# Will this change to a Trainium2 kernel pass its check?

The kernel runs 3 model parts in a row (fastc, vitl, phimoe) on the 8 cores of one Trainium2 chip. It is written with Tile and Bass and kept as a source tree under src/, which a build step joins into one file. The check builds it, runs it in the instruction-level simulator with the race detector on, and compares the outputs with a reference. The source before the change passes.

## The change

~~~diff
--- a/src/fastc/conv.py
+++ b/src/fastc/conv.py
@@ -62,10 +62,10 @@
         keep_warm(m, 7)
         for g in range(GROUPS):
             turner.flip(xn_block(g), 4, xn[g])
+            keep_warm(m, 2 if g else 4, 4)
             hT = turner.scaled(f.hT[:, g, :, :], 4, lambda k: f.cols("g_c", k), lambda k: f.cols("b_c", k), alone=g == 0)
             made = gates = gated(m, f, g, hT)
-        tanh = act.now()
-        done.at(tanh, f.gate)
+        done.at(act.now(), f.gate, m.arena.pairs[0])
         keep_warm(m, 2)
         pe.wait(made, zero)
         conved = []
@@ -80,15 +80,16 @@
         keep_warm(m, 4)
         def turned_dw(g):
             turner.flip(xn_block(g), 4, xn[g])
+            keep_warm(m, 2, 3)
             return turner.scaled(f.hT[:, g, :, :], 4, lambda k: f.cols("g_dw", k), lambda k: f.cols("b_dw", k), ACT.Silu)
         done.at(pe.now(), f.u)
-        done.at(gates, f.gate, f.u)
+        done.at(gates, f.gate, f.u, m.arena.pairs[1])
         pe.wait(xn[1])
         project(m, f, done, "b_pw2", f.pw2, turned_dw, range(4))
         done.at(pe.now(), f.hT)
         stay_warm(m, 7)
         done.pe = [f.mix_got, m.const.ident, m.const.pick, f.rows, f.late.rows, f.pw1, f.diag, f.pw2, *m.arena.pairs[0:3]]
-        done.act = [f.late.cols, m.arena.pairs[0]]
-        done.dve = [f.x, *s.own(), *s.xn, f.late.cols, f.mask, m.arena.pairs[1]]
+        done.act = [f.late.cols]
+        done.dve = [f.x, *s.own(), *s.xn, f.late.cols, f.mask]
         done.pool = [s.rstd, s.mv, m.const.half, f.u]
 
--- a/src/fastc/ffn.py
+++ b/src/fastc/ffn.py
@@ -2,7 +2,7 @@
 from src.common.engines import Banks, section
 from src.common.names import ACT, ALU
 from src.common.norms import Turner, in_turn
-from src.common.warm import stay_warm
+from src.common.warm import keep_warm
 from src.fastc.config import GROUPS, HIDDEN, ROWS
 TILES = 6
 def add_bias(m, out, rows, r, n):
@@ -33,6 +33,7 @@
         for g in range(GROUPS):
             turner.flip(lambda k: s.xn[g][0:ROWS, 128 * k : 128 * k + 128], 4)
             done.at(pe.now(), s.xn[g])
+            keep_warm(m, 2 if g else 5, 3)
             hT = turner.scaled(f.hT[:, g, :, :], 4, lambda k: f.cols("g_" + tag, k), lambda k: f.cols("b_" + tag, k), alone=g == 0)
             if g == 0:
                 meanwhile.emit()
--- a/src/fastc/qkv.py
+++ b/src/fastc/qkv.py
@@ -3,6 +3,7 @@
 from src.common.exchange import swap
 from src.common.names import ACT, ALU
 from src.common.norms import Turner, in_turn
+from src.common.warm import keep_warm
 from src.fastc.config import GROUPS, HALO, OWN, OWN_ROWS, ROWS
 from src.fastc.ffn import add_bias
 HALF = OWN // 2
@@ -36,12 +37,13 @@
             sent[g, i] = dve.did(nc.vector.tensor_tensor(out, by_head(f.straight[:, i, :]), by_head(f.turned[:, i, :]), ALU.add))
         for g in range(GROUPS):
             turner.flip(lambda k: s.xn[g][0:ROWS, 128 * k : 128 * k + 128], 4)
+            keep_warm(m, 2 if g else 5, 3)
             hT = turner.scaled(f.hT[:, g, :, :], 4, lambda k: f.cols("g_a", k), lambda k: f.cols("b_a", k), alone=g == 0)
             project(g, 0, hT)
             project(g, 1, hT)
             rotate(g, 0)
             rotate(g, 1)
-        done.pe = [*s.xn, f.late.rows, m.const.ident, f.hT, f.wqk, f.rot, f.raw, *m.arena.pairs[0:2]]
+        done.pe = [*s.xn, f.late.rows, m.const.ident, m.const.pick, f.hT, f.wqk, f.rot, f.raw, *m.arena.pairs[0:2]]
         done.act = [f.raw, f.late.cols, m.arena.pairs[0]]
         done.dve = [f.late.cols, f.trigT, f.raw, f.straight, f.turned, f.qk, m.arena.pairs[1]]
 def values(m, f):
~~~

## Review

The diff adds keep_warm calls in src/fastc/conv.py, src/fastc/ffn.py and src/fastc/qkv.py, and drops the stay_warm import from src/fastc/ffn.py. Where are keep_warm and stay_warm defined, imported and called over the whole of src/, and does src/fastc/ffn.py still use stay_warm?

~~~text
$ grep -rnE 'keep_warm|stay_warm|const\.pick|\bpick\b' src
src/vitl/mlp.py:5:from src.common.warm import keep_warm
src/vitl/mlp.py:33:        keep_warm(m, 11)
src/vitl/mlp.py:38:        keep_warm(m, 3)
src/vitl/mlp.py:39:        done.pe = [v.mix_got, m.const.ident, m.const.pick, v.b_o, v.mixT, v.wo, *s.xn, m.arena.pairs[0], m.arena.pairs[2], m.arena.pairs[3]]
src/vitl/fold.py:33:        done.pe = [v.raw, v.ba16, v.bv, m.const.pick, m.arena.pairs[1]]
src/vitl/fold.py:47:    dve.wait(pe.did(nc.tensor.matmul(ps, lhsT=m.const.pick[0:1, 0, 0:1], rhs=v.bv[:, :], start=False, stop=True)))
src/vitl/enter.py:4:from src.common.warm import keep_warm, stay_warm
src/vitl/enter.py:36:        keep_warm(m, 4)
src/vitl/enter.py:39:        stay_warm(m, 11, dve.now())
src/vitl/enter.py:40:        done.pe = [v.c_all[0], v.folded, m.const.ident, m.const.pick, m.arena.pairs[0], m.arena.pairs[1]]
src/vitl/enter.py:61:        done.pe = [v.c_all[1], v.c, v.folded, v.bv2, m.const.pick, *m.arena.pairs]
src/vitl/attend.py:5:from src.common.warm import stay_warm
src/vitl/attend.py:29:        stay_warm(m, 8, a.pair_free[0])
src/vitl/attend.py:31:        done.pe = [v.qT, v.kT, v.V, v.top, m.const.minus, m.const.ident, m.const.pick, *v.PT, *m.arena.pairs]
src/common/warm.py:2:    pick = m.const.pick[:, :, :].rearrange("p j c -> p (j c)")
src/common/warm.py:3:    return m.nc.tensor.matmul(out, lhsT=m.const.ident[:, :], rhs=pick[:, 0:512], start=True, stop=True)
src/common/warm.py:4:def stay_warm(m, n, free=None):
src/common/warm.py:6:    keep_warm(m, n - 1)
src/common/warm.py:8:def keep_warm(m, n, bank=0):
src/common/consts.py:8:        self.pick = at("pick", [128, 4, WIDE], BF16, offset + 512)
src/common/consts.py:16:        pool.wait(pool.did(g.memset(self.pick[:, :, :], 0.0)))
src/common/consts.py:17:        pool.did(g.affine_select(out=self.pick[:, :, :], in_=self.pick[:, :, :], compare_op=ALU.not_equal, fill=1.0, base=0,
src/common/consts.py:22:        return [self.ident, self.minus, self.pick, self.half]
src/common/consts.py:24:    return m.nc.tensor.matmul(out, lhsT=m.const.pick[:, j, 0:n], rhs=rows, start=first, stop=last)
src/fastc/start.py:4:from src.common.warm import keep_warm
src/fastc/start.py:54:        keep_warm(m, 11)
src/fastc/start.py:59:        done.pe = [m.const.ident, m.const.pick, m.arena.pairs[0]]
src/fastc/final.py:4:from src.common.warm import keep_warm
src/fastc/final.py:20:        keep_warm(m, 9 if g else 1)
src/fastc/final.py:27:        done.pe = [f.norm.xn[g], m.const.ident, m.const.pick, m.arena.pairs[0], m.arena.pairs[3]]
src/fastc/conv.py:5:from src.common.warm import keep_warm, stay_warm
src/fastc/conv.py:62:        keep_warm(m, 7)
src/fastc/conv.py:69:        keep_warm(m, 2)
src/fastc/conv.py:80:        keep_warm(m, 4)
src/fastc/conv.py:89:        stay_warm(m, 7)
src/fastc/conv.py:90:        done.pe = [f.mix_got, m.const.ident, m.const.pick, f.rows, f.late.rows, f.pw1, f.diag, f.pw2, *m.arena.pairs[0:3]]
src/fastc/ffn.py:5:from src.common.warm import stay_warm
src/fastc/ffn.py:53:        done.pe += [up, *down, f.rows, columns.rows, m.const.ident, m.const.pick, f.hid, m.arena.pairs[2]]
src/fastc/attend.py:4:from src.common.warm import keep_warm, stay_warm
src/fastc/attend.py:35:        keep_warm(m, 13)
(43 lines in all)
~~~

The result showed both definitions in src/common/warm.py and an import of stay_warm at src/fastc/ffn.py:5 with no call in that file. It also placed keep_warm with a third parameter, bank, at line 8, to which the diff passes 3 or 4. Following that definition: what does keep_warm write, and does it wait or count anything?

~~~text
$ cat -n src/common/warm.py | sed -n '1,20p'
1	def idle_matmul(m, out):
2	    pick = m.const.pick[:, :, :].rearrange("p j c -> p (j c)")
3	    return m.nc.tensor.matmul(out, lhsT=m.const.ident[:, :], rhs=pick[:, 0:512], start=True, stop=True)
4	def stay_warm(m, n, free=None):
5	    m.pe.wait(free)
6	    keep_warm(m, n - 1)
7	    m.pe.did(idle_matmul(m, m.arena.bank(0)))
8	def keep_warm(m, n, bank=0):
9	    for _ in range(n):
10	        idle_matmul(m, m.arena.bank(bank))
~~~

The lines showed that keep_warm issues matmuls with start and stop true into m.arena.bank(bank), with no wait and no count. The hazard is thus a write into PSUM bank 3 or 4 that nothing orders behind its readers. From the hunk of src/fastc/conv.py: which waits stand before the keep_warm places, and who reads pairs[0], pairs[1] and pairs[2] there?

~~~text
$ cat -n src/fastc/conv.py | sed -n '1,80p'
1	from src.common.consts import add_row
2	from src.common.engines import section
3	from src.common.names import ACT, ALU
4	from src.common.norms import Turner, in_turn
5	from src.common.warm import keep_warm, stay_warm
6	from src.fastc.config import EPS, GROUPS, HALO, ROWS, TAPS, WINDOW
7	from src.fastc.ffn import add_bias
8	def project(m, f, done, key, w, hT, order):
9	    nc, pe, dve, made = m.nc, m.pe, m.dve, []
10	    for g in range(GROUPS):
11	        add_row(m, m.arena.bank(4 + g)[0:ROWS, :], *f.row(key), ROWS)
12	    for g in range(GROUPS):
13	        ps, ticks = m.arena.bank(4 + g)[0:ROWS, :], hT(g)
14	        for n, k in enumerate(order):
15	            pe.wait(ticks[k])
16	            last = nc.tensor.matmul(ps, lhsT=f.hT[:, g, k, :], rhs=w[:, k, :], start=False, stop=n == 3)
17	        made.append(pe.did(last))
18	    def add(g):
19	        dve.wait(made[g])
20	        t = dve.did(nc.vector.tensor_tensor(f.x[:, g, :], m.arena.bank(4 + g)[0:ROWS, :], f.x[:, g, :], ALU.add))
21	        if key == "b_pw2":
22	            done.at(t, m.arena.pairs[2])
23	        return f.x[:, g, :], t
24	    out = f.norm.norm_both(m, [lambda: add(0), lambda: add(1)], EPS)
25	    for g in range(GROUPS if key == "b_pw2" else 0):
26	        done.at(out[g], f.norm.xn[g])
27	    return out
28	def gated(m, f, g, hT):
29	    nc, pe, act, dve = m.nc, m.pe, m.act, m.dve
30	    (rows, at), first = f.row("b_pw1"), f.late.at["b_pw1"]
31	    for bank, half in ((g, 1), (2 + g, 0)):
32	        for t in range(4):
33	            ps, c = m.arena.bank(bank)[:, t * ROWS : (t + 1) * ROWS], 512 * half + 128 * t
34	            for n, k in enumerate(in_turn(4, g == 0)):
35	                pe.wait(hT[k])
36	                nc.tensor.matmul(ps, lhsT=f.pw1[:, k, c : c + 128], rhs=f.hT[:, g, k, :], start=n == 0, stop=False)
37	            last = add_bias(m, ps, f.late.rows, first + 4 * half + t, ROWS)
38	        ready = pe.did(last)
39	        src = m.arena.bank(bank)[:, 0 : 4 * ROWS].rearrange("p (k t) -> p k t", t=ROWS)
40	        if half:
41	            act.wait(ready)
42	            gate = act.did(nc.scalar.activation(out=f.gate[:, g, :, :], in_=src, func=ACT.Tanh, scale=0.5))
43	        else:
44	            dve.wait(ready, gate)
45	            c = HALO + g * ROWS
46	            made = dve.did(nc.vector.scalar_tensor_tensor(f.u[:, :, c : c + ROWS], f.gate[:, g, :, :], 1.0, src, ALU.add, ALU.mult))
47	    dve.wait(made)
48	    c = WINDOW if g else HALO
49	    return dve.did(nc.vector.tensor_scalar(f.u[:, :, c : c + HALO], f.u[:, :, c : c + HALO], f.mask[:, g : g + 1], None, ALU.mult))
50	def conv(m, f):
51	    nc, pe, act, dve, pool, s = m.nc, m.pe, m.act, m.dve, m.pool, f.norm
52	    xn_block = lambda g: lambda k: s.xn[g][0:ROWS, 128 * k : 128 * k + 128]
53	    with section(m, "conv") as done:
54	        turner = Turner(m, done, f.hT, ROWS)
55	        for c in (slice(0, HALO), slice(HALO + WINDOW, 224)):
56	            zero = pool.did(nc.gpsimd.memset(f.u[:, :, c], 0.0))
57	        def turned_mix(g):
58	            turner.flip(lambda k: f.mix_got[:, g, 128 * k : 128 * k + 128], 4)
59	            return turner.plain(f.hT[:, g, :, :], 4)
60	        xn = project(m, f, done, "b_o", f.wo, turned_mix, in_turn(4))
61	        done.at(pe.now(), f.wo)
62	        keep_warm(m, 7)
63	        for g in range(GROUPS):
64	            turner.flip(xn_block(g), 4, xn[g])
65	            hT = turner.scaled(f.hT[:, g, :, :], 4, lambda k: f.cols("g_c", k), lambda k: f.cols("b_c", k), alone=g == 0)
66	            made = gates = gated(m, f, g, hT)
67	        tanh = act.now()
68	        done.at(tanh, f.gate)
69	        keep_warm(m, 2)
70	        pe.wait(made, zero)
71	        conved = []
72	        for g in range(GROUPS):
73	            for t in range(4):
74	                ps = m.arena.bank(4 + g)[:, t * 128 : t * 128 + 128]
75	                for j in range(TAPS):
76	                    c = g * ROWS + j
77	                    last = nc.tensor.matmul(ps, lhsT=f.u[:, t, c : c + 128], rhs=f.diag[:, t, j, :], start=j == 0, stop=j == TAPS - 1)
78	            conved.append((m.arena.bank(4 + g)[0:ROWS, :], pe.did(last)))
79	        xn = s.norm_both(m, [lambda: conved[0], lambda: conved[1]], EPS)
80	        keep_warm(m, 4)
~~~

The hunk of src/fastc/qkv.py puts such writes into bank 3 between turner.flip and turner.scaled. Which banks do the projection and rotation of src/fastc/qkv.py use, who reads them, and which wait precedes the next write?

~~~text
$ cat -n src/fastc/qkv.py | sed -n '1,75p'
1	from src.common.consts import add_row
2	from src.common.engines import section
3	from src.common.exchange import swap
4	from src.common.names import ACT, ALU
5	from src.common.norms import Turner, in_turn
6	from src.fastc.config import GROUPS, HALO, OWN, OWN_ROWS, ROWS
7	from src.fastc.ffn import add_bias
8	HALF = OWN // 2
9	def queries_keys(m, f):
10	    nc, pe, act, dve, s = m.nc, m.pe, m.act, m.dve, f.norm
11	    first = f.late.n - 8
12	    with section(m, "queries_keys") as done:
13	        turner, raw_in, rot_in, sent = Turner(m, done, f.hT, ROWS), {}, {}, {}
14	        def project(g, i, hT):
15	            pe.wait(raw_in.get((g - 1, i)))
16	            for a in range(4):
17	                ps = m.arena.bank(i)[:, a * HALF : (a + 1) * HALF]
18	                for n, k in enumerate(in_turn(4, g == 0)):
19	                    pe.wait(hT[k])
20	                    nc.tensor.matmul(ps, lhsT=f.wqk[:, k, 4 * i + a, :, :].rearrange("p c e -> p (c e)"), rhs=f.hT[:, g, k, OWN_ROWS[g]], start=n == 0, stop=False)
21	                last = add_bias(m, ps, f.late.rows, first + 4 * i + a, HALF)
22	            act.wait(pe.did(last), rot_in.get((g - 1, i)))
23	            raw_in[g, i] = act.did(nc.scalar.copy(out=f.raw[:, i, :], in_=m.arena.bank(i)[:, 0 : 4 * HALF]))
24	        def rotate(g, i):
25	            ps, heads = m.arena.bank(2 + i)[:, 0 : 4 * HALF], [128, 4, HALF]
26	            pe.wait(raw_in[g, i], rot_in.get((g - 1, i)))
27	            turned = pe.did(nc.tensor.matmul(ps, lhsT=f.rot[:, :], rhs=f.raw[:, i, :], start=True, stop=True))
28	            cos, sin = (f.trigT[:, c, HALF * g : HALF * g + HALF].unsqueeze(1).to_broadcast(heads) for c in range(2))
29	            by_head = lambda t: t.rearrange("p (a t) -> p a t", a=4)
30	            dve.wait(raw_in[g, i])
31	            straight = dve.did(nc.vector.tensor_tensor(by_head(f.straight[:, i, :]), by_head(f.raw[:, i, :]), cos, ALU.mult))
32	            dve.wait(turned)
33	            rot_in[g, i] = dve.did(nc.vector.tensor_tensor(by_head(f.turned[:, i, :]), by_head(ps), sin, ALU.mult))
34	            dve.wait(straight, rot_in[g, i])
35	            out = f.qk[:, 4 * i : 4 * i + 4, HALF * g : HALF * g + HALF]
36	            sent[g, i] = dve.did(nc.vector.tensor_tensor(out, by_head(f.straight[:, i, :]), by_head(f.turned[:, i, :]), ALU.add))
37	        for g in range(GROUPS):
38	            turner.flip(lambda k: s.xn[g][0:ROWS, 128 * k : 128 * k + 128], 4)
39	            hT = turner.scaled(f.hT[:, g, :, :], 4, lambda k: f.cols("g_a", k), lambda k: f.cols("b_a", k), alone=g == 0)
40	            project(g, 0, hT)
41	            project(g, 1, hT)
42	            rotate(g, 0)
43	            rotate(g, 1)
44	        done.pe = [*s.xn, f.late.rows, m.const.ident, f.hT, f.wqk, f.rot, f.raw, *m.arena.pairs[0:2]]
45	        done.act = [f.raw, f.late.cols, m.arena.pairs[0]]
46	        done.dve = [f.late.cols, f.trigT, f.raw, f.straight, f.turned, f.qk, m.arena.pairs[1]]
47	def values(m, f):
48	    nc, pe, act = m.nc, m.pe, m.act
49	    with section(m, "values") as done:
50	        for g in range(GROUPS):
51	            ps = m.arena.bank(4 + g)[0:HALF, :]
52	            add_row(m, ps, *f.row("b_v"), HALF)
53	            for k in range(4):
54	                last = nc.tensor.matmul(ps, lhsT=f.hT[:, g, k, OWN_ROWS[g]], rhs=f.wv[:, k, :], start=False, stop=k == 3)
55	            act.wait(pe.did(last))
56	            act.did(nc.scalar.copy(out=f.v[g][:, :, :].rearrange("p s c -> p (s c)"), in_=ps))
57	        act.did(nc.scalar.activation(out=f.rinv[:, 1:2], in_=m.const.half[0:84, 0:1], func=ACT.Exp))
58	        done.pe = [m.const.pick, f.rows, f.hT, f.wv, m.arena.pairs[2]]
59	        done.act = [*f.v, f.rinv, m.const.half, m.arena.pairs[2]]
60	def to_heads(f):
61	    return (swap(f.qT[0:64, HALO : HALO + 1280].rearrange("p (r t) -> p r t", t=OWN), f.qk[0:64, :, :], "R p S t -> S p R t"),
62	            swap(f.kT[0:64, :].rearrange("p (r t) -> p r t", t=OWN), f.qk[64:128, :, :], "R p S t -> S p R t"))
63	def values_to_heads(f):
64	    return (swap(f.V[0:HALF, 0:8, 0:64], f.v[0][:, :, :], "R p S c -> S p R c"),
65	            swap(f.V[HALF:128, 0:8, 0:64], f.v[1][0:48, :, :], "R p S c -> S p R c"),
66	            swap(f.V[:, 8:10, 0:64], f.v[1][48:HALF, :, :], "R (j p) S c -> S (R p) j c", p=16))
~~~

Lines 24-33 of src/fastc/qkv.py showed rotate(0, 1) writing bank 3 and DVE reading it as rot_in[0, 1], which PE waits for at line 26 in rotate(1, 1). The new keep_warm stands ahead of that. In conv.py gated(0) leaves DVE reading bank 2. Which code defines Turner, in_turn, section, wait, did, at and bank, so that the waits inside flip can be read?

~~~text
$ grep -rnE 'class |def (flip|scaled|plain|wait|did|now|at|bank|section|norm_both|in_turn)\b' src/common
src/common/arena.py:4:class Arena:
src/common/arena.py:10:    def at(self, name, shape, dtype, offset):
src/common/arena.py:16:    def bank(self, i):
src/common/engines.py:2:class Line:
src/common/engines.py:5:    def did(self, ins):
src/common/engines.py:9:    def wait(self, *ticks):
src/common/engines.py:17:    def now(self):
src/common/engines.py:19:class Done:
src/common/engines.py:22:    def at(self, tick, *tensors):
src/common/engines.py:26:def section(m, name):
src/common/engines.py:42:class Banks:
src/common/stream.py:9:class Stream:
src/common/machine.py:7:class Machine:
src/common/consts.py:3:class Consts:
src/common/columns.py:2:class Columns:
src/common/attention.py:4:class Attention:
src/common/exchange.py:5:class Opened:
src/common/norms.py:2:class Norm:
src/common/norms.py:31:    def norm_both(self, m, made, eps):
src/common/norms.py:41:def in_turn(tiles, alone=False):
src/common/norms.py:44:class Turner:
src/common/norms.py:47:    def flip(self, src, tiles, xn=None):
src/common/norms.py:59:    def plain(self, out, tiles, cols=None):
src/common/norms.py:68:    def scaled(self, out, tiles, gain, bias, func=ACT.Identity, alone=False):
~~~

The grep placed Turner, flip, plain and scaled in src/common/norms.py:44-68, and Line, Done and section in src/common/engines.py. Which PSUM pair does flip write, which waits does it put on PE, and which engine and order drain it, so that PE's second flip might or might not imply that DVE has finished rotate(0, 1) or gated(0)?

~~~text
$ cat -n src/common/norms.py | sed -n '28,95p'
28	    def norm(self, m, g, x, eps, ready):
29	        self.part(m, g, 0, x, ready)
30	        return self.apply(m, g, x, eps)
31	    def norm_both(self, m, made, eps):
32	        x0, t = made[0]()
33	        self.part(m, 0, 0, x0, t)
34	        root = self.measure(m, 0, eps)
35	        x1, t1 = made[1]()
36	        first = self.apply(m, 0, x0, eps, root)
37	        self.part(m, 1, 0, x1, t1)
38	        return [first, self.apply(m, 1, x1, eps)]
39	    def own(self):
40	        return [self.stats, self.mv, self.rstd]
41	def in_turn(tiles, alone=False):
42	    half = tiles // 2
43	    return list(range(tiles)) if alone else [k for j in range(half) for k in (half + j, j)]
44	class Turner:
45	    def __init__(self, m, done, home, rows, p=None):
46	        self.m, self.done, self.home, self.rows, self.p, self.free = m, done, home, rows, p or slice(0, rows), [None, None]
47	    def flip(self, src, tiles, xn=None):
48	        m, half, ticks = self.m, tiles // 2, []
49	        for i in range(2):
50	            m.pe.wait(xn, self.free[i])
51	            for j in range(half):
52	                to = m.arena.bank16(6 + i)[:, j * self.rows : (j + 1) * self.rows]
53	                t = m.nc.tensor.transpose(to, src(i * half + j), m.const.ident[self.p, self.p])
54	            ticks.append(m.pe.did(t))
55	        self.flipped = ticks
56	        return ticks
57	    def _bank(self, i, half):
58	        return self.m.arena.bank16(6 + i)[:, 0 : half * self.rows].rearrange("p (k t) -> p k t", t=self.rows)
59	    def plain(self, out, tiles, cols=None):
60	        m, half, ticks, cols = self.m, tiles // 2, [], cols or slice(0, self.rows)
61	        for i, line in enumerate((m.act, m.dve)):
62	            line.wait(self.flipped[i])
63	            src, dst = self._bank(i, half)[:, :, cols], out[:, i * half : (i + 1) * half, :]
64	            self.free[i] = line.did(m.nc.scalar.copy(out=dst, in_=src) if i == 0 else m.nc.vector.tensor_copy(out=dst, in_=src))
65	            ticks += [self.free[i]] * half
66	            self.done.at(self.free[i], m.arena.pairs[3], self.home)
67	        return ticks
68	    def scaled(self, out, tiles, gain, bias, func=ACT.Identity, alone=False):
69	        m, half, ticks = self.m, tiles // 2, []
70	        for i in range(2):
71	            by_act = i == 0 or alone or func != ACT.Identity
72	            line = m.act if by_act else m.dve
73	            line.wait(self.flipped[i])
74	            for j in range(half):
75	                k, src = i * half + j, self._bank(i, half)[:, j, :]
76	                if by_act:
77	                    t = m.nc.scalar.activation(out=out[:, k, :], in_=src, func=func, scale=gain(k), bias=bias(k))
78	                else:
79	                    t = m.nc.vector.tensor_scalar(out[:, k, :], src, gain(k), bias(k), ALU.mult, ALU.add)
80	                ticks.append(line.did(t))
81	            self.free[i] = ticks[-1]
82	            self.done.at(ticks[-1], m.arena.pairs[3], self.home)
83	        self.done.at(self.flipped[1], m.arena.pairs[3])
84	        return ticks
~~~

The earlier grep placed Line.wait, Line.did, Done and section in src/common/engines.py:2-42, and the diff edits done lists in conv.py and qkv.py and done.at in conv.py. How do wait and did count, and what does done.at record for a tensor that is in no list?

~~~text
$ cat -n src/common/engines.py | sed -n '1,60p'
1	from contextlib import contextmanager
2	class Line:
3	    def __init__(self, sem, engine):
4	        self.engine, self.sem, self.n, self.seen = engine, sem, 0, {}
5	    def did(self, ins):
6	        ins.then_inc(self.sem, 1)
7	        self.n += 1
8	        return self, self.n
9	    def wait(self, *ticks):
10	        for tick in ticks:
11	            if tick is None:
12	                continue
13	            line, n = tick
14	            if self.seen.get(line, 0) < n:
15	                self.engine.wait_ge(line.sem, n)
16	                self.seen[line] = n
17	    def now(self):
18	        return self, self.n
19	class Done:
20	    def __init__(self):
21	        self.pe, self.act, self.dve, self.pool, self.more = [], [], [], [], {}
22	    def at(self, tick, *tensors):
23	        line, n = tick
24	        self.more.setdefault((line.sem, n), []).extend(tensors)
25	@contextmanager
26	def section(m, name):
27	    lines = {"pe": m.pe, "act": m.act, "dve": m.dve, "pool": m.pool}
28	    for line in lines.values():
29	        line.n, line.seen = 0, {}
30	    done, table = Done(), {}
31	    with m.tc.tile_critical(name=name, done=table):
32	        yield done
33	        for key, line in lines.items():
34	            tensors = getattr(done, key)
35	            assert line.n > 0 or not tensors, (name, key)
36	            if line.n:
37	                table.setdefault((line.sem, line.n), []).extend(whole(t) for t in tensors)
38	        for key, tensors in done.more.items():
39	            table.setdefault(key, []).extend(whole(t) for t in tensors)
40	def whole(t):
41	    return t[(slice(None),) * len(t.shape)]
42	class Banks:
43	    def __init__(self, m, banks):
44	        self.m, self.banks, self.turn, self.free = m, banks, 0, {}
45	    def take(self):
46	        b = self.banks[self.turn % len(self.banks)]
47	        self.turn += 1
48	        self.m.pe.wait(self.free.get(b))
49	        return b
50	    def give(self, b, tick):
51	        self.free[b] = tick
~~~

The earlier grep placed Arena and its bank method in src/common/arena.py:4-16, and the diff passes banks 3 and 4 and pairs[0], pairs[1]. How does bank(i) map to pairs, and how large is a bank?

~~~text
$ cat -n src/common/arena.py | sed -n '1,40p'
1	from src.common.names import BF16, F32
2	SLAB_BYTES = 212_000
3	BANK = 512
4	class Arena:
5	    def __init__(self, nc):
6	        self.nc = nc
7	        self.base = (nc.sbuf_base + 31) // 32 * 32
8	        self.slab = nc.alloc_sbuf_tensor("slab", [128, SLAB_BYTES // 4], F32)
9	        self.pairs = [nc.alloc_psum_tensor(f"banks{2 * i}{2 * i + 1}", [128, 2, BANK], F32) for i in range(4)]
10	    def at(self, name, shape, dtype, offset):
11	        size = 4 if dtype == F32 else 2
12	        for n in shape[1:]:
13	            size *= n
14	        assert offset % 32 == 0 and offset + size <= SLAB_BYTES, (name, offset, size)
15	        return self.nc.alloc_sbuf_tensor_at(name, shape, dtype, offset=self.base + offset)
16	    def bank(self, i):
17	        return self.pairs[i // 2][:, i % 2, :]
18	    def bank16(self, i):
19	        return self.bank(i).bitcast(BF16)
~~~

The hunk of src/fastc/ffn.py puts keep_warm with count 5 then 2 and bank 3 after each flip, and the grep showed that its done.pe line 53 names pairs[2]. Which banks do the up and down products of src/fastc/ffn.py use, which engine reads bank 3, and does PE wait for that reader before the new idle matmuls?

~~~text
$ cat -n src/fastc/ffn.py | sed -n '1,60p'
1	from src.common.consts import add_row
2	from src.common.engines import Banks, section
3	from src.common.names import ACT, ALU
4	from src.common.norms import Turner, in_turn
5	from src.common.warm import stay_warm
6	from src.fastc.config import GROUPS, HIDDEN, ROWS
7	TILES = 6
8	def add_bias(m, out, rows, r, n):
9	    return m.nc.tensor.matmul(out, lhsT=rows[:, :], rhs=m.const.ident[:, r : r + 1].to_broadcast([128, n]), start=False, stop=True)
10	def up_group(m, f, g, up, columns, key, hT, banks):
11	    nc, pe, act, ticks = m.nc, m.pe, m.act, []
12	    for first in range(0, 16, TILES):
13	        b, n = banks.take(), min(TILES, 16 - first)
14	        for t in range(first, first + n):
15	            ps = m.arena.bank(b)[:, (t - first) * ROWS : (t - first + 1) * ROWS]
16	            for i, k in enumerate(in_turn(4, g == 0)):
17	                pe.wait(hT[k])
18	                nc.tensor.matmul(ps, lhsT=up[:, k, t * 128 : (t + 1) * 128], rhs=f.hT[:, g, k, :], start=i == 0, stop=False)
19	            last = add_bias(m, ps, columns.rows, columns.at[key] + t, ROWS)
20	        act.wait(pe.did(last))
21	        src, out = m.arena.bank(b)[:, 0 : n * ROWS], f.hid[:, g, first : first + n, :].rearrange("p k t -> p (k t)")
22	        t = act.did(nc.scalar.activation(out=out, in_=src, func=ACT.Silu))
23	        banks.give(b, t)
24	        ticks += [t] * n
25	    return ticks
26	def ffn(m, f, x, tag, up, down, meanwhile, tail, now=(0, 1)):
27	    nc, pe, act, s = m.nc, m.pe, m.act, f.norm
28	    rows, columns = 16 // len(down), f.early if tag == "f1" else f.late
29	    row, at = f.row("b_" + tag + "down")
30	    with section(m, "ffn_" + tag) as done:
31	        meanwhile.before()
32	        turner, banks, hid = Turner(m, done, f.hT, ROWS), Banks(m, (0, 1, 2, 3)), []
33	        for g in range(GROUPS):
34	            turner.flip(lambda k: s.xn[g][0:ROWS, 128 * k : 128 * k + 128], 4)
35	            done.at(pe.now(), s.xn[g])
36	            hT = turner.scaled(f.hT[:, g, :, :], 4, lambda k: f.cols("g_" + tag, k), lambda k: f.cols("b_" + tag, k), alone=g == 0)
37	            if g == 0:
38	                meanwhile.emit()
39	            hid.append(up_group(m, f, g, up, columns, f"b_{tag}up", hT, banks))
40	        meanwhile.later(hid[1][0])
41	        done.at(pe.now(), f.hT, m.arena.pairs[0], m.arena.pairs[1])
42	        done.at(act.now(), m.arena.pairs[0], m.arena.pairs[1])
43	        for g in range(GROUPS):
44	            ps = m.arena.bank(4 + g)[0:ROWS, :]
45	            add_row(m, ps, row, at, ROWS)
46	            for k in range(16):
47	                pe.wait(hid[g][k])
48	                last = nc.tensor.matmul(ps, lhsT=f.hid[:, g, k, :], rhs=down[k // rows][:, k % rows, :], start=False, stop=k == 15)
49	            made = pe.did(last)
50	            if g in now:
51	                join(m, f, done, x, g, made, tail)
52	        meanwhile.end()
53	        done.pe += [up, *down, f.rows, columns.rows, m.const.ident, m.const.pick, f.hid, m.arena.pairs[2]]
54	        done.act += [columns.cols, f.hid]
55	        done.dve += [f.x, *s.own(), columns.cols]
56	        done.pool += [s.rstd, s.mv, m.const.half]
57	        meanwhile.last(done)
58	def join(m, f, done, x, g, made, tail):
59	    m.dve.wait(made)
60	    t = m.dve.did(m.nc.vector.scalar_tensor_tensor(f.x[:, g, :], m.arena.bank(4 + g)[0:ROWS, :], 0.5, x[:, g, :], ALU.mult, ALU.add))
~~~

In qkv.py flip(1) waits only for free from scaled(0), on ACT; rotate(0, 1)'s DVE read of bank 3 stays unordered: a firing hazard. In conv.py made (line 70) guards bank 3; bank 4 follows xn[0]. In ffn.py banks go 0, 1, 2, then 3, 0, 1. From meanwhile.before and meanwhile.emit there: which hooks exist, and do their lines touch banks?

~~~text
$ grep -rnE 'def (before|emit|later|end|last)\b|meanwhile|class .*:|arena\.bank\(|queries_keys\(|OWN =|OWN,|HALF =|OWN_ROWS =|ROWS =' src/fastc
src/fastc/config.py:2:OWN, HALO = 160, 4
src/fastc/config.py:5:OWN_ROWS = (slice(HALO, ROWS), slice(0, ROWS - HALO))
src/fastc/start.py:5:from src.fastc.config import EPS, GROUPS, HALO, OWN, ROWS, TAPS
src/fastc/start.py:10:    for queue, out, first, n in ((q, f.xin[HALO:ROWS, 0, :], pid * OWN, 80), (nc.scalar, f.xin[0:80, 1, :], p * OWN + 80, 80),
src/fastc/start.py:11:                                 (q, f.xin[0:HALO, 0, :], ((pid + 7) & 7) * OWN + (OWN - HALO), HALO), (nc.scalar, f.xin[80:ROWS, 1, :], ((p + 1) & 7) * OWN, HALO)):
src/fastc/start.py:55:        pe.did(nc.tensor.matmul(m.arena.bank(0)[:, 0:128], lhsT=m.const.ident[:, :], rhs=m.const.ident[:, :], start=True, stop=True))
src/fastc/start.py:63:class Meanwhile:
src/fastc/start.py:66:    def before(self):
src/fastc/start.py:71:    def emit(self):
src/fastc/start.py:84:    def later(self, tick):
src/fastc/start.py:91:    def end(self):
src/fastc/start.py:102:    def last(self, done):
src/fastc/state.py:4:from src.fastc.config import BCAST, BROW, COLS, DIAG, GROUPS, HALO, HT, MASK, MIX, NORM, OWN, ROWS, S, TAPS, TRIG, WINDOW, X
src/fastc/state.py:8:class Fastc:
src/fastc/conv.py:11:        add_row(m, m.arena.bank(4 + g)[0:ROWS, :], *f.row(key), ROWS)
src/fastc/conv.py:13:        ps, ticks = m.arena.bank(4 + g)[0:ROWS, :], hT(g)
src/fastc/conv.py:20:        t = dve.did(nc.vector.tensor_tensor(f.x[:, g, :], m.arena.bank(4 + g)[0:ROWS, :], f.x[:, g, :], ALU.add))
src/fastc/conv.py:33:            ps, c = m.arena.bank(bank)[:, t * ROWS : (t + 1) * ROWS], 512 * half + 128 * t
src/fastc/conv.py:39:        src = m.arena.bank(bank)[:, 0 : 4 * ROWS].rearrange("p (k t) -> p k t", t=ROWS)
src/fastc/conv.py:74:                ps = m.arena.bank(4 + g)[:, t * 128 : t * 128 + 128]
src/fastc/conv.py:78:            conved.append((m.arena.bank(4 + g)[0:ROWS, :], pe.did(last)))
src/fastc/ffn.py:15:            ps = m.arena.bank(b)[:, (t - first) * ROWS : (t - first + 1) * ROWS]
src/fastc/ffn.py:21:        src, out = m.arena.bank(b)[:, 0 : n * ROWS], f.hid[:, g, first : first + n, :].rearrange("p k t -> p (k t)")
src/fastc/ffn.py:26:def ffn(m, f, x, tag, up, down, meanwhile, tail, now=(0, 1)):
src/fastc/ffn.py:31:        meanwhile.before()
src/fastc/ffn.py:38:                meanwhile.emit()
src/fastc/ffn.py:40:        meanwhile.later(hid[1][0])
src/fastc/ffn.py:44:            ps = m.arena.bank(4 + g)[0:ROWS, :]
src/fastc/ffn.py:52:        meanwhile.end()
src/fastc/ffn.py:57:        meanwhile.last(done)
src/fastc/ffn.py:60:    t = m.dve.did(m.nc.vector.scalar_tensor_tensor(f.x[:, g, :], m.arena.bank(4 + g)[0:ROWS, :], 0.5, x[:, g, :], ALU.mult, ALU.add))
src/fastc/attend.py:5:from src.fastc.config import GROUPS, HALO, OWN, ROWS, WINDOW
src/fastc/qkv.py:6:from src.fastc.config import GROUPS, HALO, OWN, OWN_ROWS, ROWS
src/fastc/qkv.py:8:HALF = OWN // 2
src/fastc/qkv.py:9:def queries_keys(m, f):
src/fastc/qkv.py:17:                ps = m.arena.bank(i)[:, a * HALF : (a + 1) * HALF]
src/fastc/qkv.py:23:            raw_in[g, i] = act.did(nc.scalar.copy(out=f.raw[:, i, :], in_=m.arena.bank(i)[:, 0 : 4 * HALF]))
src/fastc/qkv.py:25:            ps, heads = m.arena.bank(2 + i)[:, 0 : 4 * HALF], [128, 4, HALF]
src/fastc/qkv.py:51:            ps = m.arena.bank(4 + g)[0:HALF, :]
~~~

The grep placed the hooks in class Meanwhile, src/fastc/start.py:63-102, and OWN = 160 in src/fastc/config.py:2, so HALF is 80 and rotate reads columns 0 to 320 of bank 3, inside the 512 that the idle matmul writes. Do the hooks of Meanwhile touch PSUM bank 3 or add PE work around the idle matmuls of src/fastc/ffn.py?

~~~text
$ cat -n src/fastc/start.py | sed -n '48,107p'
48	        load_rest(m, f, done, stream)
49	    with section(m, "constants") as done:
50	        f.norm.clear(m)
51	        m.const.make(m)
52	        done.pool = [*m.const.all(), f.norm.mv]
53	    with section(m, "first_norm") as done:
54	        keep_warm(m, 11)
55	        pe.did(nc.tensor.matmul(m.arena.bank(0)[:, 0:128], lhsT=m.const.ident[:, :], rhs=m.const.ident[:, :], start=True, stop=True))
56	        act.did(nc.scalar.activation(out=f.rinv[:, 0:1], in_=m.const.half[0:ROWS, 0:1], func=ACT.Silu))
57	        for g, t in enumerate(f.norm.norm_both(m, [lambda g=g: (f.xin[:, g, :], None) for g in range(GROUPS)], EPS)):
58	            done.at(t, f.norm.xn[g])
59	        done.pe = [m.const.ident, m.const.pick, m.arena.pairs[0]]
60	        done.act = [m.const.half, f.rinv]
61	        done.dve = [f.xin, *f.norm.own()]
62	        done.pool = [m.const.half, f.norm.mv, f.norm.rstd]
63	class Meanwhile:
64	    def __init__(self, m, f):
65	        self.m, self.f = m, f
66	    def before(self):
67	        m, f = self.m, self.f
68	        ticks = [c.turn(m, bank, scaled) for c, bank, scaled in ((f.early, 5, ()), (f.taps, 4, (("taps", 0, 36, 0.5),)))]
69	        m.act.wait(ticks[0])
70	        m.dve.wait(ticks[1])
71	    def emit(self):
72	        m, f, nc, dve = self.m, self.f, self.m.nc, self.m.dve
73	        for k in range(4):
74	            for j in range(TAPS):
75	                dve.did(nc.vector.tensor_scalar(f.diag[:, k, j, :], m.const.ident[:, :], f.taps("taps", 4 * j + k), None, ALU.mult))
76	        zero = [dve.did(nc.vector.memset(t, 0.0)) for t in (f.rot[:, :], f.qT[:, :], f.kT[:, :])][-1]
77	        dve.wait(zero)
78	        dve.did(nc.vector.memset(f.kT[64:65, :], 1.0))
79	        dve.did(nc.vector.memset(f.V[:, :, 64:65], 1.0))
80	        for a in (0, 64):
81	            dve.did(nc.vector.tensor_copy(out=f.rot[a : a + 32, a + 32 : a + 64], in_=m.const.ident[a : a + 32, a : a + 32]))
82	            dve.did(nc.vector.tensor_copy(out=f.rot[a + 32 : a + 64, a : a + 32], in_=m.const.minus[a + 32 : a + 64, a + 32 : a + 64]))
83	        self.made = dve.now()
84	    def later(self, tick):
85	        m, f, nc, act = self.m, self.f, self.m.nc, self.m.act
86	        for j in range(2):
87	            for g in range(2):
88	                self.trig = act.did(nc.scalar.copy(out=f.trig[:, j, g, :, :], in_=f.angles[:, j, g, :].unsqueeze(1).to_broadcast([80, 4, 32])))
89	        for c, w in enumerate((f.wq, f.wk)):
90	            act.did(nc.scalar.copy(out=f.wqk[:, :, :, c, :], in_=w[:, :, :].rearrange("p k (h c) -> p k h c", c=64)))
91	    def end(self):
92	        m, f, nc, pe, act = self.m, self.f, self.m.nc, self.m.pe, self.m.act
93	        f.late.turn(m, 0, line=act)
94	        pe.wait(self.trig)
95	        for j in range(2):
96	            ps = m.arena.bank16(1)[:, j * OWN : (j + 1) * OWN]
97	            for g in range(2):
98	                last = nc.tensor.transpose(ps[:, g * 80 : g * 80 + 80], f.trig[:, j, g, :, :].rearrange("p c n -> p (c n)"), m.const.ident[0:80, 0:80])
99	        act.wait(pe.did(last))
100	        act.did(nc.scalar.copy(out=f.trigT[:, :, :].rearrange("p j t -> p (j t)"), in_=m.arena.bank16(1)[:, 0 : 2 * OWN]))
101	        pe.wait(act.now())
102	    def last(self, done):
103	        f, m = self.f, self.m
104	        done.pe += [f.taps.rows, f.late.rows, f.trig]
105	        done.act += [f.trig, f.angles, f.wqk, f.wq, f.wk, f.late.cols, f.trigT, m.arena.pairs[0]]
106	        done.at(self.made, f.diag, f.taps.cols, m.const.ident, m.const.minus, f.rot, f.qT, f.kT, f.V)
~~~

The hooks printed name banks 4 and 5 in before, banks 0 and 1 in end and none in emit, so bank 3 of ffn.py stays free of them. One side is open: conv.py passes xn[g] to flip, and bank 4 was read by add(0) of project. From norm_both in src/common/norms.py: does the tick of apply follow the read in add(0)?

~~~text
$ cat -n src/common/norms.py | sed -n '1,31p'
1	from src.common.names import ACT, ALU, BF16, F32
2	class Norm:
3	    def __init__(self, m, name, rows, groups, width, offset, first=0):
4	        self.rows, self.groups, self.width, self.p = rows, groups, width, slice(first, first + rows)
5	        self.parts = max(1, width // 512)
6	        at = m.arena.at
7	        self.stats = at(name + "_stats", [128, groups, self.parts, 6], F32, offset)
8	        offset += (groups * self.parts * 24 + 31) // 32 * 32
9	        self.mv = at(name + "_mv", [128, groups, 2], F32, offset)
10	        self.rstd = at(name + "_rstd", [128, groups], F32, offset + 32)
11	        self.xn = [at(f"{name}_xn{g}", [128, width], BF16, offset + 64 + 2 * width * g) for g in range(groups)]
12	    def clear(self, m):
13	        return m.pool.did(m.nc.gpsimd.memset(self.mv[:, :, :], 1.0))
14	    def part(self, m, g, c, x, ready):
15	        m.dve.wait(ready)
16	        self.last = m.dve.did(m.nc.vector.bn_stats(out=self.stats[self.p, g, c, :], in_=x))
17	    def measure(self, m, g, eps):
18	        nc, dve, pool, p = m.nc, m.dve, m.pool, self.p
19	        dve.wait(self.last)
20	        dve.wait(dve.did(nc.vector.bn_aggr(out=self.mv[p, g, :], in_=self.stats[p, g, :, :])))
21	        pool.wait(dve.did(nc.vector.tensor_scalar(self.mv[p, g, 1:2], self.mv[p, g, 1:2], eps, None, ALU.add)))
22	        return pool.did(nc.gpsimd.tensor_tensor(self.rstd[:, g : g + 1], self.mv[:, g, 1:2], m.const.half[:, 0:1], ALU.pow))
23	    def rows_of(self, g):
24	        return self.mv[self.p, g, 0:1], self.rstd[self.p, g : g + 1]
25	    def apply(self, m, g, x, eps, root=None):
26	        m.dve.wait(root or self.measure(m, g, eps))
27	        return m.dve.did(m.nc.vector.tensor_scalar(self.xn[g][self.p, :], x, *self.rows_of(g), ALU.subtract, ALU.mult))
28	    def norm(self, m, g, x, eps, ready):
29	        self.part(m, g, 0, x, ready)
30	        return self.apply(m, g, x, eps)
31	    def norm_both(self, m, made, eps):
~~~

Lines 25-38 of norms.py showed apply(0) as a DVE instruction after the add(0) read, so the wait on xn[0] closes bank 4 in conv.py. The hazard left firing is bank 3 in qkv.py. No line that was read shows how Tile treats the moved release entries. Does the check report a race between the PE write and the DVE read of bank 3?

## Verdict

1. The change adds idle matmuls, which warm.py:8-10 issues without wait or count into all 512 columns of a bank, and moves releases of pairs[0] and pairs[1].
2. ffn.py: line 32 hands out banks 0, 1, 2 in group 0 and 3, 0, 1 in group 1; the bank 3 idle matmuls precede its first use on PE, and the Meanwhile hooks (start.py:63-106) name no bank 3. Closed.
3. conv.py bank 4: flip waits for xn[0], the apply tick (norms.py:25-38), on DVE after add(0). Closed. Bank 3: its DVE reader in gated(1) precedes made, awaited at line 70. Closed.
4. Releases in conv.py: act.now() follows the last tanh, and gates follows the DVE reads of pairs[1]; PE keeps pairs[0:3] to its end. Tile's handling was not read, so this stays open, weighed low.
5. qkv.py: rotate(0, 1) writes bank 3, and DVE reads columns 0 to 320 at line 33 (HALF = 160 // 2, 4 * 80). Before, PE overwrote bank 3 only in rotate(1, 1), after the wait on rot_in[0, 1] at line 26. Now keep_warm(m, 2, 3) for g = 1 comes right after flip, whose waits are free ticks of scaled(0), on ACT because alone is true. PE's other earlier waits, hT and raw_in, are ACT ticks too. Nothing orders the overwrite behind the DVE read: data race.

Forecast: data race.

## The check

~~~text
tile_stack_fastc_vitl_phimoe.py: 35 modules, 1507 lines
E   concourse.bass_interp.WorkerRaceCondition: Worker process crashed during simulation: 1 (exit code 1), 2 (exit code 1), 3 (exit code 1), 4 (exit code 1), 5 (exit code 1), 6 (exit code 1), 7 (exit code 1), 8 (exit code 1)
E   Worker 1 raised bass_rust.PsumBankConflict: PSUM bank conflict (core 0): DVE READ(banks23) and the earlier PE WRITE(banks23) both use PSUM bank 3, partitions 0-31, and nothing orders them: the earlier instruction is PE instruction #285 and engine DVE is only synchronized with PE instructions through #279. Two engines may not access one 2048-byte PSUM bank within the same 32-partition quadrant at the same time, reads included and whether or not their bytes overlap (here partitions 0-127 on PE and 0-127 on DVE): the bank is one single-ported RAM per partition and the hardware does not arbitrate. On trn2 the NEFF runs to completion and NRT reports TRAINIUM_NC_ERROR_TYPE_PSUM_COLLISION (NRT_EXEC_COMPLETED_WITH_ERR, code 1004), a colliding read can return corrupted data and a colliding Activation or DVE write is mostly dropped; measured for every pairing of a PE write, an Activation read or write and a DVE read or write in one block, clean across quadrants and across banks. Order the two with a semaphore wait, or put them on different banks. (neuron-cc's scheduler fences such pairs, i
E   Prior Instruction I-818 :  PE Matmult out=[dt.float32@banks23_set+512:[[1024, 128], [1, 512]]] in=[dt.bfloat16@timed_kernel/pick_96_set:[[672, 128], [1, 512]], dt.bfloat16@timed_kernel/ident_94_set:[[128, 128], [1, 128]]] start_tensor_calc=True stop_tensor_calc=True tile_size=(128, 128) tile_position=(0, 0)  layer=timed_kernel
E   Current Instruction I-809 : DVE TensorTensor wait:S[did_pe]>=23 out=[dt.bfloat16@timed_kernel/fc_turned_128_set+320:[[640, 128], [1, 320]]] in=[dt.float32@banks23_set+512:[[1024, 128], [1, 320]], dt.bfloat16@timed_kernel/fc_trigT_121_set+160:[[320, 128], [0, 4], [1, 80]]] op=AluOpType.mult  update:S[did_dve]++1 layer=timed_kernel
E   Prior WRITE AP: PhysicalAccessPattern(ap=[[1024, 128], [1, 512]], offset=512, dtype=dt.float32, dynamic_ap_info=None, memref='banks23', memsetref='banks23_set', shape_register=None, bass_ap=None)
E   Current READ AP: PhysicalAccessPattern(ap=[[1024, 128], [1, 320]], offset=512, dtype=dt.float32, dynamic_ap_info=None, memref='banks23', memsetref='banks23_set', shape_register=None, bass_ap=None)
E   Prior Instruction Traceback:
E     File "test_sim_stack_fastc_vitl_phimoe.py", line 1161, in test_tile_stack_fastc_vitl_phimoe
E       _rtest()
E     File "test_sim_stack_fastc_vitl_phimoe.py", line 867, in test_tile_stack_fastc_vitl_phimoe
E       _ret = tile_stack_fastc_vitl_phimoe_kernel(tc, ins, outs)
E     File "src/main.py:12, in tile_stack_fastc_vitl_phimoe_kernel
E       schedule__run(common_machine__Machine(tc, ins, outs))
E     File "src/schedule.py:81, in schedule__run
E       schedule__fastc(m, f, v, h, stream)
E     File "src/schedule.py:27, in schedule__fastc
E       fastc_qkv__queries_keys(m, f)
E     File "src/fastc/qkv.py:40, in fastc_qkv__queries_keys
E       common_warm__keep_warm(m, 2 if g else 5, 3)
E     File "src/common/warm.py:10, in common_warm__keep_warm
E       common_warm__idle_matmul(m, m.arena.bank(bank))
E     File "src/common/warm.py:3, in common_warm__idle_matmul
E       return m.nc.tensor.matmul(out, lhsT=m.const.ident[:, :], rhs=pick[:, 0:512], start=True, stop=True)
E   Current Instruction Traceback:
E     File "test_sim_stack_fastc_vitl_phimoe.py", line 1161, in test_tile_stack_fastc_vitl_phimoe
E       _rtest()
E     File "test_sim_stack_fastc_vitl_phimoe.py", line 867, in test_tile_stack_fastc_vitl_phimoe
E       _ret = tile_stack_fastc_vitl_phimoe_kernel(tc, ins, outs)
E     File "src/main.py:12, in tile_stack_fastc_vitl_phimoe_kernel
E       schedule__run(common_machine__Machine(tc, ins, outs))
E     File "src/schedule.py:81, in schedule__run
E       schedule__fastc(m, f, v, h, stream)
E     File "src/schedule.py:27, in schedule__fastc
E       fastc_qkv__queries_keys(m, f)
E     File "src/fastc/qkv.py:45, in fastc_qkv__queries_keys
E       rotate(g, 1)
E     File "src/fastc/qkv.py:34, in rotate
E       rot_in[g, i] = dve.did(nc.vector.tensor_tensor(by_head(f.turned[:, i, :]), by_head(ps), sin, common_names__ALU.mult))
E   (The other workers' errors are in this exception's `raised`, and on stderr.)
1 failed
~~~

## Finding the cause

The check answered that question with a PsumBankConflict on bank 3, between the PE idle matmul of src/fastc/qkv.py:40 and the DVE read of line 34. Lines read earlier show bank 0 has ACT as reader in line 23's copy, awaited by PE in rotate(0, 0). Does moving the group 1 idle matmuls to bank 0 let the kernel pass?

The message names a PsumBankConflict on bank 3 (banks23, offset 512): the DVE multiply in rotate (src/fastc/qkv.py:34) waits for did_pe at 23, which covers PE instruction 279, while the idle matmul from line 40, PE instruction 285, is unordered with it. In group 0, rotate(0, 1) fills bank 3 and DVE then reads it. PE goes on to group 1: flip waits only for ACT ticks of scaled(0), then the line added by the change, keep_warm(m, 2 if g else 5, 3), overwrites bank 3. PE's first wait that covers rot_in[0, 1] comes in project(1, 0), on the DVE tick hT[2], too late. Bank 0 is safe at that point: ACT's copy of it gives raw_in[0, 0], which PE awaits in rotate(0, 0), and its next PE write is project(1, 0), behind the idle matmuls.

~~~diff
--- a/src/fastc/qkv.py
+++ b/src/fastc/qkv.py
@@ -37,7 +37,7 @@
             sent[g, i] = dve.did(nc.vector.tensor_tensor(out, by_head(f.straight[:, i, :]), by_head(f.turned[:, i, :]), ALU.add))
         for g in range(GROUPS):
             turner.flip(lambda k: s.xn[g][0:ROWS, 128 * k : 128 * k + 128], 4)
-            keep_warm(m, 2 if g else 5, 3)
+            keep_warm(m, 2 if g else 5, 0 if g else 3)
             hT = turner.scaled(f.hT[:, g, :, :], 4, lambda k: f.cols("g_a", k), lambda k: f.cols("b_a", k), alone=g == 0)
             project(g, 0, hT)
             project(g, 1, hT)
~~~

The kernel likely passes: group 0 keeps bank 3, which has no earlier reader within the section, and group 1 uses bank 0, whose ACT reader PE has already awaited. pairs[0] is in done.pe already, so no release changes. The idle matmul counts stay the same.

~~~text
tile_stack_fastc_vitl_phimoe.py: 35 modules, 1507 lines
Relative error of output 0 in the simulator: 3.696e-03
Relative error of output 1 in the simulator: 4.542e-03
Relative error of output 2 in the simulator: 5.443e-03
1 passed
~~~

## Why

In queries_keys (src/fastc/qkv.py), rotate(0, 1) fills PSUM bank 3 on PE, and a DVE multiply then reads it, giving rot_in[0, 1]. The change put keep_warm(m, 2, 3) for group 1 after flip, whose wait calls there name ACT ticks from scaled(0). The idle matmuls in src/common/warm.py carry no wait, and PE's first wait that covers rot_in[0, 1] comes later, in project(1, 0), on the DVE tick hT[2]. The check reported a PsumBankConflict on banks23: PE instruction 285 against DVE synchronized through 279. Moving the group 1 idle matmuls alone to bank 0, whose ACT reader's tick raw_in[0, 0] PE awaits in rotate(0, 0), gave a pass.

In queries_keys, group 1's PE writes to bank 3 held where they followed the wait on rot_in[0, 1], and failed where idle matmuls preceded it.

Read before the verdict: src/common/warm.py:1-20, src/fastc/conv.py:1-80, src/fastc/qkv.py:1-75, src/common/norms.py:28-95, src/common/engines.py:1-60, src/common/arena.py:1-40, src/fastc/ffn.py:1-60, src/fastc/start.py:48-107, src/common/norms.py:1-31.
